# Will this change to a Trainium2 kernel pass its check?

The kernel runs 3 model parts in a row (mamba780, stable3, mt5d) on the 8 cores of one Trainium2 chip. It is written with Tile and Bass and kept as a source tree under src/, which a build step joins into one file. The check builds it, runs it in the instruction-level simulator with the race detector on, and compares the outputs with a reference. The source before the change passes.

## The change

~~~diff
--- a/src/schedule.py
+++ b/src/schedule.py
@@ -40,18 +40,18 @@
     fold.weights(core, s, 1)
     bias.add(2, warm)
     fold.weights(core, s, 2)
-    kt.pump(CHUNK)
     bias.diagonals(m.acts)
     bias_rows = bias.rows()
     cached = stable_plan.Values(core)
-    kt.pump(CHUNK, act_only=True)
+    kt.pump(CHUNK)
     xn = norm.normalized(core, s, y0)
+    kt.pump(4, act_only=True, banks=(0, 1, 6, 7))
+    h = norm.transposed(core, s, xn)
+    kt.pump(1, act_only=True)
+    rows, v = qkv.project(core, s, h, bias_rows)
     kt.pump(2, act_only=True)
-    h = norm.transposed(core, s, xn)
-    rows, v = qkv.project(core, s, h, bias_rows)
-    kt.pump(3, act_only=True)
     turned, prod, own = qkv.turned(core, s, rows)
-    kt.pump(2, act_only=True)
+    kt.pump(4, act_only=True)
     spread = scores.spread_queries(core, s, tab, turned, kt)
     out = stable_plan.Output(core)
     out.load("near")
@@ -81,15 +81,14 @@
     t.load_memory()
     t.load_qkv()
     t.load_memory_weights()
-    t.load_square("o")
     mix.chunk(2, cached)
     mix.group_total(1)
     mix.chunk(3, cached)
     mix.chunk(4, cached)
+    mix.chunk(5, cached)
     mix.group_total(2)
     mix.begin(new, v)
     mix.fold(values.FOLDS[0])
-    mix.chunk(5, cached)
     mix.fold(values.FOLDS[1])
     mix.fold(values.FOLDS[2])
     mixes = oproj.exchange(core, s, mix.out)
@@ -100,14 +99,15 @@
     Warmer(core, 7, "mixes").run(8)
     x2 = oproj.near(core, s, mixes, out, y0)
     stream.hold(x2)
+    t.load_square("o")
     t.load_square("cq")
     Warmer(core, 7, "x2").run(6)
     h, x0 = mt5_norm.first(core, t, x2)
     rows = mt5_self.project(core, t, h)
+    t.load_square("co")
     t.load_gate_up()
-    t.load_square("co")
+    t.load_down()
     out.load("far")
-    t.load_down()
     Warmer(core, 7, "qkv").run(6)
     xs = mt5_self.run(core, t, rows, x0, mask, h_self)
     keys, vals = mt5_memory.exchange(core, t, keys, vals)
--- a/src/stable3/fold.py
+++ b/src/stable3/fold.py
@@ -23,10 +23,10 @@
         nc.vector.tensor_copy(high[:], columns[:])
         nc.vector.scalar_tensor_tensor(low[:], high[:], -1.0, columns[:], op0=ALU.mult, op1=ALU.add)
         self.diag = spare.tile([BLOCK, BLOCKS, 2, BLOCK], BF, name="s_biasdiag")
-        for m in range(BLOCKS):
-            for i, part in enumerate((columns, low)):
-                dst = self.diag[:, m, i, :]
-                nc.vector.tensor_scalar(dst, ident[:BLOCK, :BLOCK], part[:BLOCK, m : m + 1], None, op0=ALU.mult)
+        shape = [BLOCK, BLOCKS, BLOCK]
+        eye = ident[:BLOCK, :BLOCK].unsqueeze(1).to_broadcast(shape)
+        for i, part in enumerate((columns, low)):
+            nc.vector.tensor_tensor(self.diag[:, :, i, :], eye, part[:BLOCK, :].unsqueeze(2).to_broadcast(shape), op=ALU.mult)
     def rows(self):
         core, nc, half = self.core, self.core.nc, WIDTH // 2
         ps = core.arena.bank(4, [c.B, 2, 512], name="s_biasrowps")
--- a/src/stable3/keys.py
+++ b/src/stable3/keys.py
@@ -13,7 +13,7 @@
     def block(self, pair, k):
         i = pair * c.BLOCKS + k
         return self.chunks[i // CHUNK_BLOCKS][:, i % CHUNK_BLOCKS, :]
-    def pump(self, units, act_only=False):
+    def pump(self, units, act_only=False, banks=(0, 1)):
         nc = self.core.nc
         for _ in range(min(units, UNITS - self.done)):
             first = self.done * PER_BANK
@@ -21,7 +21,7 @@
             if at == 0:
                 self.chunks.append(self.keys.transposed_chunk(chunk))
             flat = self.keys.raw[chunk][:].rearrange("p b f -> p (b f)")
-            ps = self.core.arena.bank(self.done % 2, [P, PER_BANK, P], BF, name=f"s_ktps{self.done}")
+            ps = self.core.arena.bank(banks[self.done % len(banks)], [P, PER_BANK, P], BF, name=f"s_ktps{self.done}")
             for j in range(PER_BANK):
                 transpose(self.core, ps[:, j, :], flat[:, (at + j) * P : (at + j + 1) * P])
             dst = self.chunks[chunk][:, at : at + PER_BANK, :]
--- a/src/stable3/softmax.py
+++ b/src/stable3/softmax.py
@@ -8,6 +8,7 @@
         self.core = core
         self.p = t([P, c.B * c.SLO, c.HEADS], BF, name="s_p")
         core.nc.gpsimd.memset(self.p[:], 0.0)
+        self.flat = t([P, c.B * c.SLO], BF, name="s_exp")
         self.part = t([P, c.B], F32, name="s_pmax")
         self.top = t([c.B, c.HEADS], F32, name="s_max")
         self.wide = t([c.B, c.HEADS, c.SHI], F32, name="s_maxwide")
@@ -29,9 +30,10 @@
         nc.tensor.transpose(ps[:], self.wide[bs, :, :].rearrange("b n s -> b (n s)"), core.consts.ident32[bs, bs])
         by_b, cols = self._by_b(g, s), self._cols(g)
         nc.vector.tensor_tensor(by_b, by_b, ps[:].unsqueeze(2).to_broadcast([P, GROUP, c.SLO]), op=ALU.subtract)
+        nc.scalar.activation(self.flat[:, cols], s[:, cols], ACT.Exp, scale=c.SCALE)
         for n in range(c.HEADS):
             rows = slice(n * c.SHI, (n + 1) * c.SHI)
-            nc.scalar.activation(self.p[rows, cols, n], s[rows, cols], ACT.Exp, scale=c.SCALE)
+            nc.vector.tensor_copy(self.p[rows, cols, n], self.flat[rows, cols])
     def _bs(self, g):
         return slice(g * GROUP, (g + 1) * GROUP)
     def _cols(self, g):
~~~

## Review

The change reorders pumps, weight loads and chunk calls, and adds the tile s_exp. What does src/schedule.py hold around the changed lines, and in what order do the phases run?

~~~text
$ cat -n src/schedule.py | sed -n '1,80p'
1	from src.common.consts import Consts
2	from src.common.warm import Warmer
3	from src.mamba780 import layer as mamba
4	from src.mamba780 import outproj as mamba_out
5	from src.mamba780 import plan as mamba_plan
6	from src.mt5d import layer as mt5
7	from src.mt5d import memory as mt5_memory
8	from src.mt5d import norm as mt5_norm
9	from src.mt5d import plan as mt5_plan
10	from src.mt5d import selfattn as mt5_self
11	from src.mt5d.blocks import PAIRS, SLOTS, Heads
12	from src.stable3 import fold, norm, oproj, qkv, scores, softmax, tables, values
13	from src.stable3 import keys as stable_keys
14	from src.stable3 import plan as stable_plan
15	CHUNK = 5
16	def run(core):
17	    nc, stream = core.nc, core.stream
18	    nc.scalar.preload_act_table_set(Consts.LN_EXP)
19	    core.consts = Consts(core)
20	    m = mamba_plan.Weights(core)
21	    m_out = mamba_out.Output(core, m)
22	    s = stable_plan.Weights(core)
23	    for i in range(3):
24	        s.load(i)
25	    kt = stable_keys.Transposer(core)
26	    for i in range(6):
27	        kt.load(i)
28	    s.load_small(core)
29	    t_gains = mt5_plan.Gains(core)
30	    m_out.send(*mamba.front(core, m))
31	    warm = Warmer(core, 0, "fold")
32	    tab = tables.Tables(core, s)
33	    s.small_vectors(core)
34	    t_gains = t_gains.columns(core)
35	    bias = fold.Bias(core, s)
36	    bias.add(0, warm)
37	    fold.weights(core, s, 0, warm)
38	    y0 = m_out.finish()
39	    bias.add(1, warm)
40	    fold.weights(core, s, 1)
41	    bias.add(2, warm)
42	    fold.weights(core, s, 2)
43	    kt.pump(CHUNK)
44	    bias.diagonals(m.acts)
45	    bias_rows = bias.rows()
46	    cached = stable_plan.Values(core)
47	    kt.pump(CHUNK, act_only=True)
48	    xn = norm.normalized(core, s, y0)
49	    kt.pump(2, act_only=True)
50	    h = norm.transposed(core, s, xn)
51	    rows, v = qkv.project(core, s, h, bias_rows)
52	    kt.pump(3, act_only=True)
53	    turned, prod, own = qkv.turned(core, s, rows)
54	    kt.pump(2, act_only=True)
55	    spread = scores.spread_queries(core, s, tab, turned, kt)
56	    out = stable_plan.Output(core)
57	    out.load("near")
58	    own = qkv.own_scores(core, prod, own)
59	    sc, sm = scores.CacheScores(core, s, kt, spread), softmax.Softmax(core, s)
60	    mix = values.Mix(core, s, tab, sm.p)
61	    sc.chunk(CHUNK)
62	    sc.chunk(CHUNK)
63	    sm.row_parts(0, sc.out)
64	    sc.chunk()
65	    sm.row_maximum(0, own, 2)
66	    sc.chunk()
67	    sm.exponents(0, sc.out, 3)
68	    sm.row_parts(1, sc.out)
69	    sc.chunk()
70	    sm.row_maximum(1, own, 2)
71	    sc.chunk()
72	    sm.exponents(1, sc.out, 3)
73	    sm.row_parts(2, sc.out)
74	    mix.group_total(0)
75	    mix.chunk(0, cached)
76	    sm.row_maximum(2, own, 2)
77	    mix.chunk(1, cached)
78	    sm.exponents(2, sc.out, 3)
79	    new = sm.new_weights(own)
80	    t = mt5_plan.Weights(core, t_gains)
~~~

Lines 1 to 80 show pumps at 43, 47, 49, 52 and 54, before spread_queries at 55, and sm.exponents at 67, 72 and 78. What follows from line 80 on: where are load_square and load_down placed?

~~~text
$ cat -n src/schedule.py | sed -n '80,150p'
80	    t = mt5_plan.Weights(core, t_gains)
81	    t.load_memory()
82	    t.load_qkv()
83	    t.load_memory_weights()
84	    t.load_square("o")
85	    mix.chunk(2, cached)
86	    mix.group_total(1)
87	    mix.chunk(3, cached)
88	    mix.chunk(4, cached)
89	    mix.group_total(2)
90	    mix.begin(new, v)
91	    mix.fold(values.FOLDS[0])
92	    mix.chunk(5, cached)
93	    mix.fold(values.FOLDS[1])
94	    mix.fold(values.FOLDS[2])
95	    mixes = oproj.exchange(core, s, mix.out)
96	    memt = mt5_memory.transposed(core, t)
97	    keys, vals = mt5_memory.project(core, t, memt)
98	    mask = mt5_self.causal(core, t)
99	    h_self, h_cross = Heads(core, t, PAIRS, "t_qself"), Heads(core, t, SLOTS, "t_qcross")
100	    Warmer(core, 7, "mixes").run(8)
101	    x2 = oproj.near(core, s, mixes, out, y0)
102	    stream.hold(x2)
103	    t.load_square("cq")
104	    Warmer(core, 7, "x2").run(6)
105	    h, x0 = mt5_norm.first(core, t, x2)
106	    rows = mt5_self.project(core, t, h)
107	    t.load_gate_up()
108	    t.load_square("co")
109	    out.load("far")
110	    t.load_down()
111	    Warmer(core, 7, "qkv").run(6)
112	    xs = mt5_self.run(core, t, rows, x0, mask, h_self)
113	    keys, vals = mt5_memory.exchange(core, t, keys, vals)
114	    xc = mt5.cross_half(core, t, xs, keys, vals, h_cross)
115	    mt5.mlp_half(core, t, xc, oproj.Far(core, s, mixes, out, y0, x2))
~~~

Line 55 hands the key transposer kt to scores.spread_queries after the pumps. How does src/stable3/keys.py split the units and choose the copying engine?

~~~text
$ cat -n src/stable3/keys.py | sed -n '1,60p'
1	from src.common.transpose import transpose
2	from src.common.types import BF, P
3	from src.stable3 import config as c
4	from src.stable3 import plan
5	PER_BANK = 8
6	CHUNK_BLOCKS = plan.CHUNK // 2 * c.BLOCKS
7	UNITS = c.PAIRS * c.BLOCKS // PER_BANK
8	class Transposer:
9	    def __init__(self, core):
10	        self.core, self.keys = core, plan.Keys(core)
11	        self.done, self.chunks = 0, []
12	        self.load = self.keys.load
13	    def block(self, pair, k):
14	        i = pair * c.BLOCKS + k
15	        return self.chunks[i // CHUNK_BLOCKS][:, i % CHUNK_BLOCKS, :]
16	    def pump(self, units, act_only=False):
17	        nc = self.core.nc
18	        for _ in range(min(units, UNITS - self.done)):
19	            first = self.done * PER_BANK
20	            chunk, at = divmod(first, CHUNK_BLOCKS)
21	            if at == 0:
22	                self.chunks.append(self.keys.transposed_chunk(chunk))
23	            flat = self.keys.raw[chunk][:].rearrange("p b f -> p (b f)")
24	            ps = self.core.arena.bank(self.done % 2, [P, PER_BANK, P], BF, name=f"s_ktps{self.done}")
25	            for j in range(PER_BANK):
26	                transpose(self.core, ps[:, j, :], flat[:, (at + j) * P : (at + j + 1) * P])
27	            dst = self.chunks[chunk][:, at : at + PER_BANK, :]
28	            (nc.scalar.copy if act_only or self.done % 5 in (1, 3) else nc.vector.tensor_copy)(dst, ps[:])
29	            self.done += 1
~~~

Lines 6 and 10 of src/stable3/keys.py take CHUNK and Keys from plan. What does src/stable3/plan.py reserve for the keys, and from which places?

~~~text
$ cat -n src/stable3/plan.py | sed -n '1,80p'
1	from src.common import stream, vectors
2	from src.common.types import BF, F32, P
3	from src.common.vectors import rows_of
4	from src.stable3 import config as c
5	CHUNK = 16
6	class Weights:
7	    def __init__(self, core):
8	        self.core, self.width = core, 3 * c.COLS
9	        region = core.arena.region("wqkv")
10	        self.small = core.arena.region("l2")
11	        self.late = core.arena.region("l2b")
12	        self.tiles, self.at = [], {}
13	        for i, (first, count) in enumerate(c.TILES):
14	            blocks = list(range(first, first + count))
15	            blocks += [k + c.KX for k in blocks if k + c.KX < c.KD]
16	            self.at.update({k: (i, n) for n, k in enumerate(blocks)})
17	            size = len(blocks) * self.width
18	            t = region.tile([P, size + 8], BF, name=f"s_wqkv{i}")
19	            core.nc.vector.memset(t[:, size:], 0.0)
20	            self.tiles.append(t)
21	    def load(self, i):
22	        t, (first, count) = self.tiles[i], c.TILES[i]
23	        parts = []
24	        for j, n in enumerate("qkv"):
25	            src = self.core.ins["stable3_w_" + n]
26	            for at, start in ((0, first),) + (((count, first + c.KX),) if first + c.KX < c.KD else ()):
27	                rows = stream.rows_by_block(src[start * P : (start + count) * P, :], P)
28	                dst = t[:, at * self.width : (at + count) * self.width].rearrange("p (k c) -> p k c", k=count)
29	                parts.append((dst[:, :, j * c.COLS : (j + 1) * c.COLS], rows))
30	        self.core.stream.load(t, *parts)
31	    def blocks_of(self, tile):
32	        return [k for k, (i, _) in self.at.items() if i == tile]
33	    def columns(self, k, first, last):
34	        tile, n = self.at[k]
35	        return self.tiles[tile][:, n * self.width + first : n * self.width + last]
36	    def load_small(self, core):
37	        ins, small = core.ins, core.consts.keep
38	        self.rows = small.tile([2 * c.KD, P], BF, name="s_rows")
39	        for i, n in enumerate(("g_a", "b_a")):
40	            stream.small(core, self.rows[i * c.KD : (i + 1) * c.KD, :], rows_of(ins["stable3_" + n]), "gpsimd")
41	        self.angle_row = small.tile([1, 2 * c.HALF], BF, name="s_anglerow")
42	        for i, n in enumerate(("cos", "sin")):
43	            stream.small(core, self.angle_row[:, i * c.HALF : (i + 1) * c.HALF], ins["stable3_" + n][:, :], "gpsimd")
44	    def small_vectors(self, core):
45	        nc, t = core.nc, self.small.tile
46	        ps = vectors.columns(core, self.rows, 6, "s_rowps")
47	        self.gains, self.gains32 = t([P, 2, c.KD], BF, name="s_gains"), t([P, 2, c.KD], F32, name="s_gains32")
48	        for tile in (self.gains, self.gains32):
49	            nc.vector.tensor_copy(tile[:].rearrange("p i k -> p (i k)"), ps[:])
50	        ps = vectors.on_all_partitions(core, self.angle_row, c.B, 6, "s_angleps")
51	        self.angles = t([c.B, 2, c.HALF], F32, name="s_angles")
52	        nc.vector.tensor_copy(self.angles[:].rearrange("b i e -> b (i e)"), ps[:])
53	def cache_view(cache, first, count):
54	    return cache[first : first + count].rearrange("b h (p s) e -> (h p) b (s e)", s=c.SLO)
55	SLOT = CHUNK * c.SLO * c.E * 2
56	class Keys:
57	    def __init__(self, core):
58	        self.core, self.at = core, core.arena.region("kt").at
59	        self.raw = []
60	        for i in range(c.B // CHUNK):
61	            t = core.arena.place(self.at + (i + 1) * SLOT, [P, CHUNK, c.SLO * c.E], BF, f"s_kin{i}")
62	            self.raw.append(t)
63	    def load(self, i):
64	        t = self.raw[i]
65	        self.core.stream.load(t, (t[:], cache_view(self.core.ins["stable3_k_past"], i * CHUNK, CHUNK)))
66	    def transposed_chunk(self, i):
67	        return self.core.arena.place(self.at + i * SLOT, [P, CHUNK // 2 * c.BLOCKS, P], BF, f"s_kt{i}")
68	class Values:
69	    def __init__(self, core):
70	        region = core.arena.region("vc")
71	        self.chunks = []
72	        for i in range(c.B // CHUNK):
73	            if i == c.B // CHUNK - 1:
74	                region = core.arena.region("vlast")
75	            t = region.tile([P, CHUNK, c.SLO * c.E], BF, name=f"s_v{i}")
76	            core.stream.load(t, (t[:], cache_view(core.ins["stable3_v_past"], i * CHUNK, CHUNK)))
77	            self.chunks.append(t)
78	    def block(self, pair, k):
79	        first = pair * 2 % CHUNK
80	        t = self.chunks[pair * 2 // CHUNK]
~~~

Hazards to weigh: the weight loads moved in their queue, and chunk 5 before begin. Lines 80 to 84 of src/schedule.py build mt5_plan.Weights and make four of its load calls before mix.chunk(2) at line 85; mix.chunk(0) and mix.chunk(1) stand earlier, at lines 75 and 77. What does src/mt5d/plan.py reserve for each load?

~~~text
$ cat -n src/mt5d/plan.py | sed -n '1,80p'
1	from src.common import stream, vectors
2	from src.common.types import BF, CORES, P
3	from src.mt5d import config as c
4	class Gains:
5	    def __init__(self, core):
6	        self.rows = core.consts.keep.tile([3 * c.KD, P], BF, name="t_rows")
7	        for i, n in enumerate(("g_a", "g_c", "g_m")):
8	            stream.small(core, self.rows[i * c.KD : (i + 1) * c.KD, :], vectors.rows_of(core.ins["mt5d_" + n]), "gpsimd")
9	    def columns(self, core):
10	        ps = vectors.columns(core, self.rows, 6, "t_rowps")
11	        out = core.consts.keep.tile([P, 3, c.KD], BF, name="t_gains")
12	        core.nc.vector.tensor_copy(out[:].rearrange("p i j -> p (i j)"), ps[:])
13	        return out
14	class Weights:
15	    def __init__(self, core, gains):
16	        self.core = core
17	        self.region, self.mem_side = core.arena.region("tw"), core.arena.region("tm")
18	        self.acts = core.arena.region("l3")
19	        self.w = {}
20	        self.gains = gains
21	    def load_qkv(self):
22	        w = self.w["qkv"] = self.region.tile([P, 3, c.KD, c.COLS], BF, name="t_wqkv")
23	        parts = [(w[:, i, :, :], stream.rows_by_block(self._dram(n), P)) for i, n in enumerate("qkv")]
24	        self.core.stream.load(w, *parts)
25	    def load_memory(self):
26	        load = self.core.stream.load
27	        self.mem = self.region.tile([P, c.MB, c.D], BF, name="t_mem")
28	        load(self.mem, (self.mem[:], self.core.ins["mt5d_mem"].rearrange("(p m) d -> p m d", m=c.MB)))
29	    def load_memory_weights(self):
30	        load = self.core.stream.load
31	        for n in ("ck", "cv"):
32	            w = self.w[n] = self.region.tile([P, c.KD, c.SLOT], BF, name="t_w" + n)
33	            load(w, (w[:], stream.rows_by_block(self._dram(n), P)))
34	    def load_square(self, n):
35	        if n == "co":
36	            w = self.w[n] = self.region.tile([c.SLOT, CORES * c.D], BF, name="t_wco")
37	            src = stream.rows_by_block(self._dram(n), c.SLOT)
38	            self.core.stream.load(w, (w[:].rearrange("p (j c) -> p j c", j=CORES), src))
39	            return
40	        size = c.KD * c.D
41	        w = self.region.tile([P, size + c.PAD], BF, name="t_w" + n)
42	        if n == "cq":
43	            self.core.nc.gpsimd.memset(w[:, size:], 0.0)
44	        self.w[n] = w
45	        dst = w[:, :size].rearrange("p (j c) -> p j c", j=c.KD)
46	        self.core.stream.load(w, (dst, stream.rows_by_block(self._dram(n), P)))
47	    def load_gate_up(self):
48	        load = self.core.stream.load
49	        for n in ("gate", "up"):
50	            w = self.w[n] = self.region.tile([P, c.KD, c.HID], BF, name="t_w" + n)
51	            load(w, (w[:], stream.rows_by_block(self._dram(n), P)))
52	    def load_down(self):
53	        load = self.core.stream.load
54	        w = self.w["down"] = self.region.tile([P, CORES * c.HB, c.COLS], BF, name="t_wdown")
55	        load(w, (w[:], stream.rows_by_block(self._dram("down"), P)))
56	    def _dram(self, n):
57	        return self.core.ins["mt5d_w_" + n][:, :]
~~~

Lines 74 to 94 of src/schedule.py call mix.chunk, group_total, begin and fold. What does src/stable3/values.py hold in PSUM across begin, chunk and fold, and does chunk 5 share a bank with them?

~~~text
$ cat -n src/stable3/values.py | sed -n '1,80p'
1	from src.common.matmul import BankGroup
2	from src.common.types import ACT, ALU, BF, F32, P
3	from src.stable3 import config as c
4	from src.stable3.softmax import GROUP
5	PAIRS_A_CHUNK = 8
6	CHUNKS = c.PAIRS // PAIRS_A_CHUNK
7	FOLDS = (range(0, 3), range(3, 5), range(5, 6))
8	class Mix:
9	    def __init__(self, core, w, tables, p):
10	        nc, t, parts = core.nc, w.late.tile, len(c.PARTS)
11	        self.core, self.tables, self.w = core, tables, w
12	        self.by_pair = p[:].rearrange("p (a c) n -> p a c n", c=c.COMBOS)
13	        self.by_slo = p[:].rearrange("p (b s) n -> p s b n", s=c.SLO)
14	        self.total = core.arena.bank(5, [P, c.B, c.HEADS], name="s_lps")
15	        self.add_total = BankGroup(nc, c.SLO * c.PAIRS * 2 // GROUP + c.HEADS)
16	        self.folded = core.arena.over("s_qspread", [P, c.PAIRS, parts, c.HEADS], BF, name="s_pv")
17	        self.out = t([c.E, c.HEADS, c.B], BF, name="s_mix")
18	    def group_total(self, g):
19	        bs = slice(g * GROUP, (g + 1) * GROUP)
20	        for s in range(c.SLO):
21	            self.add_total(self.total[:, bs, :], self.core.consts.ones[:], self.by_slo[:, s, bs, :])
22	    def begin(self, new, v):
23	        core, nc, t, parts = self.core, self.core.nc, self.w.late.tile, len(c.PARTS)
24	        diag = t([c.B, c.HEADS, c.B], BF, name="s_pdiag")
25	        for n in range(c.HEADS):
26	            nc.vector.tensor_scalar(diag[:, n, :], core.consts.ident[: c.B, : c.B], new[:, n : n + 1], None, op0=ALU.mult)
27	        for n in range(c.HEADS):
28	            self.add_total(self.total[:, :, n], core.consts.ones[: c.B, :], diag[:, n, :])
29	        self.inverse = t([c.E, c.B, c.HEADS], F32, name="s_linv")
30	        nc.scalar.activation(self.inverse[:], self.total[: c.E, :, :], ACT.Ln)
31	        nc.scalar.activation(self.inverse[:], self.inverse[:], ACT.Exp, scale=-1.0)
32	        self.sums = core.arena.bank(0, [P, c.PAIRS, 2, c.HEADS], name="s_ops")
33	        self.add = BankGroup(nc, c.HEADS + len(FOLDS) * parts)
34	        by_b = self.sums[:].rearrange("e a b n -> e (a b) n")
35	        for n in range(c.HEADS):
36	            self.add(by_b[:, :, n], v[:, n * c.E : n * c.E + P], diag[:, n, :])
37	    def chunk(self, i, values):
38	        core, nc, parts = self.core, self.core.nc, len(c.PARTS)
39	        ps = core.arena.bank((4, 7, 2)[i % 3], [P, PAIRS_A_CHUNK, parts, c.HEADS], name=f"s_pvps{i}")
40	        add = BankGroup(nc, PAIRS_A_CHUNK * c.BLOCKS)
41	        first = i * PAIRS_A_CHUNK
42	        pairs = slice(first, first + PAIRS_A_CHUNK)
43	        for j in range(PAIRS_A_CHUNK):
44	            for k in range(c.BLOCKS):
45	                combos = c.combos(k)
46	                add(
47	                    ps[:, j, c.FIRST_PART[k] : c.FIRST_PART[k + 1], :],
48	                    values.block(first + j, k),
49	                    self.by_pair[:, first + j, combos[0] : combos[-1] + 1, :],
50	                )
51	        mask = self.tables.holds[:].unsqueeze(1).unsqueeze(3).to_broadcast([P, PAIRS_A_CHUNK, parts, c.HEADS])
52	        nc.vector.tensor_tensor(self.folded[:, pairs, :, :], ps[:], mask, op=ALU.mult)
53	    def fold(self, chunks):
54	        nc, first, last = self.core.nc, chunks[0] * PAIRS_A_CHUNK, (chunks[-1] + 1) * PAIRS_A_CHUNK
55	        pairs, bs = slice(first, last), slice(2 * first, 2 * last)
56	        for part, (k, combo) in enumerate(c.PARTS):
57	            self.add(self.sums[:, pairs, combo // c.SLO, :], self.tables.fold[:, k, :], self.folded[:, pairs, part, :])
58	        by_b = self.sums[:].rearrange("e a b n -> e (a b) n")
59	        dst = self.out[:].rearrange("e n b -> e b n")[:, bs, :]
60	        nc.vector.tensor_tensor(dst, by_b[: c.E, bs, :], self.inverse[:, bs, :], op=ALU.mult)
~~~

Line 55 of src/schedule.py passes kt to scores. What does src/stable3/scores.py do with kt, and how many units does it pump between reads?

~~~text
$ cat -n src/stable3/scores.py | sed -n '1,80p'
1	from src.common.matmul import BankGroup
2	from src.common.types import ACT, ALU, BF, F32, P
3	from src.stable3 import config as c
4	PAIRS_A_BANK = 16
5	PAIRS_A_CHUNK = 8
6	def spread_queries(core, w, tables, turned, kt):
7	    nc = core.nc
8	    out = w.small.tile([P, len(c.PARTS), c.PAIRS, c.HEADS], BF, name="s_qspread")
9	    for k in range(c.BLOCKS):
10	        if k > 1:
11	            kt.pump(1)
12	        ps = core.arena.bank(2 + k % 3, [P, c.PAIRS, 2, c.HEADS], name=f"s_qsps{k}")
13	        nc.tensor.matmul(ps[:], lhsT=tables.spread_block(k), rhs=turned[:], start=True, stop=True)
14	        for part in range(c.FIRST_PART[k], c.FIRST_PART[k + 1]):
15	            src = ps[:, :, c.PARTS[part][1] // c.SLO, :]
16	            mask = tables.holds[:, part : part + 1]
17	            if part % 2:
18	                nc.scalar.activation(out[:, part, :, :], src, ACT.Copy, scale=mask)
19	            else:
20	                nc.vector.tensor_scalar(out[:, part, :, :], src, mask, None, op0=ALU.mult)
21	    return out
22	class CacheScores:
23	    def __init__(self, core, w, kt, queries):
24	        self.core, self.kt, self.queries = core, kt, queries
25	        self.out = w.small.tile([P, c.B * c.SLO], F32, name="s_s")
26	        self.chunks = 0
27	    def chunk(self, units=0):
28	        pairs = range(self.chunks * PAIRS_A_CHUNK, (self.chunks + 1) * PAIRS_A_CHUNK)
29	        bank = pairs[0] // PAIRS_A_BANK
30	        if pairs[0] % PAIRS_A_BANK == 0:
31	            self.ps = self.core.arena.bank(5 + bank, [P, PAIRS_A_BANK, c.COMBOS, c.HEADS], name=f"s_sps{bank}")
32	            self.add = BankGroup(self.core.nc, PAIRS_A_BANK * c.BLOCKS)
33	        for i, pair in enumerate(pairs):
34	            self.kt.pump((i + 1) * units // len(pairs) - i * units // len(pairs))
35	            for k in range(c.BLOCKS):
36	                combos = c.combos(k)
37	                self.add(
38	                    self.ps[:, pair % PAIRS_A_BANK, combos[0] : combos[-1] + 1, :],
39	                    self.kt.block(pair, k),
40	                    self.queries[:, c.FIRST_PART[k] : c.FIRST_PART[k + 1], pair, :],
41	                )
42	        self.chunks += 1
43	        if pairs[-1] % PAIRS_A_BANK == PAIRS_A_BANK - 1:
44	            self._own_heads(bank)
45	    def _own_heads(self, bank):
46	        nc = self.core.nc
47	        flat = self.ps[:].rearrange("p a c n -> p (a c) n")
48	        cols = slice(bank * PAIRS_A_BANK * c.COMBOS, (bank + 1) * PAIRS_A_BANK * c.COMBOS)
49	        for n in range(c.HEADS):
50	            rows = slice(n * c.SHI, (n + 1) * c.SHI)
51	            (nc.vector.tensor_copy if n % 2 else nc.scalar.copy)(self.out[rows, cols], flat[rows, :, n])
~~~

The pump sum is a new hazard: 5+5+2+3+2 = 17 before, 5+4+1+2+4 = 16 after, at lines 43 to 54. Which constants of src/stable3/config.py set PAIRS and BLOCKS and so UNITS?

~~~text
$ grep -rnE '=|^def|return' src/stable3/config.py
2:B = 96
3:FIRST = P - B
4:D = 2560
5:TWICE = 1024
6:HEADS = 32 // CORES
7:E = 80
8:COLS = HEADS * E
9:KD = 20
10:KX = 12
11:TILES = ((0, 4), (4, 4), (8, 4))
12:HALF = 10
13:SLO = 4
14:SHI = 32
15:PAIRS = B // 2
16:BLOCKS = 5
17:COMBOS = 8
18:SCALE = 0.111803399
19:EPS = 1e-6
20:NEAR = 96
21:FAR = 224
22:X2 = CORES * NEAR
23:PAD = 32
24:def combos(k):
25:    return range(P * k // E, (P * k + P - 1) // E + 1)
26:PARTS = [(k, combo) for k in range(BLOCKS) for combo in combos(k)]
27:FIRST_PART = [sum(len(combos(j)) for j in range(k)) for k in range(BLOCKS + 1)]
~~~

The printed lines show pump calls in src/schedule.py and in src/stable3/scores.py lines 11 and 34, but no complete list. Which lines in the whole of src call pump or use done, and is there a further pump that makes up a missing unit?

~~~text
$ grep -rnE 'pump|\.done|UNITS|CHUNK_BLOCKS' src
src/stable3/scores.py:11:            kt.pump(1)
src/stable3/scores.py:34:            self.kt.pump((i + 1) * units // len(pairs) - i * units // len(pairs))
src/stable3/oproj.py:26:        self.done, self.heads = 0, c.D // c.E
src/stable3/oproj.py:28:        if self.done == 0:
src/stable3/oproj.py:32:        for h in range(self.done, self.done + self.heads // 2):
src/stable3/oproj.py:35:        self.done += self.heads // 2
src/stable3/keys.py:6:CHUNK_BLOCKS = plan.CHUNK // 2 * c.BLOCKS
src/stable3/keys.py:7:UNITS = c.PAIRS * c.BLOCKS // PER_BANK
src/stable3/keys.py:11:        self.done, self.chunks = 0, []
src/stable3/keys.py:15:        return self.chunks[i // CHUNK_BLOCKS][:, i % CHUNK_BLOCKS, :]
src/stable3/keys.py:16:    def pump(self, units, act_only=False):
src/stable3/keys.py:18:        for _ in range(min(units, UNITS - self.done)):
src/stable3/keys.py:19:            first = self.done * PER_BANK
src/stable3/keys.py:20:            chunk, at = divmod(first, CHUNK_BLOCKS)
src/stable3/keys.py:24:            ps = self.core.arena.bank(self.done % 2, [P, PER_BANK, P], BF, name=f"s_ktps{self.done}")
src/stable3/keys.py:28:            (nc.scalar.copy if act_only or self.done % 5 in (1, 3) else nc.vector.tensor_copy)(dst, ps[:])
src/stable3/keys.py:29:            self.done += 1
src/mamba780/inproj.py:30:        self.xg, self.weight, self.blocks, self.done = xg, weight, blocks, 0
src/mamba780/inproj.py:34:        for k in range(self.done, min(self.done + count, c.KD)):
src/mamba780/inproj.py:37:        self.done += count
src/schedule.py:43:    kt.pump(CHUNK)
src/schedule.py:47:    kt.pump(CHUNK, act_only=True)
src/schedule.py:49:    kt.pump(2, act_only=True)
src/schedule.py:52:    kt.pump(3, act_only=True)
src/schedule.py:54:    kt.pump(2, act_only=True)
src/common/matmul.py:3:        self.nc, self.total, self.done = nc, total, 0
src/common/matmul.py:5:        first, self.done = self.done == 0, self.done + 1
src/common/matmul.py:6:        return self.nc.tensor.matmul(out, lhsT=lhsT, rhs=rhs, start=first, stop=self.done == self.total, skip_group_check=True)
~~~

The pump sum is decided by these lines: UNITS = 48 * 5 / 8 = 30; scores pumps 3 + 5 + 5, so 17 + 13 = 30 before and 16 + 13 = 29 after, and no other pump exists. Unit 29, the last of s_kt5, would stay unwritten. The diff also moves the loads of o, co and down, and down now comes ahead of the far output. Which lines read the square weights o, cq and co, and are those reads after the moved loads?

~~~text
$ grep -rnE 'w\["|\.w\[|out\.load|def load|hold\(' src
src/stable3/plan.py:21:    def load(self, i):
src/stable3/plan.py:36:    def load_small(self, core):
src/stable3/plan.py:63:    def load(self, i):
src/stable3/plan.py:89:    def load(self, part):
src/mamba780/vectors.py:18:    def load_heads(self, core, w):
src/schedule.py:57:    out.load("near")
src/schedule.py:102:    stream.hold(x2)
src/schedule.py:109:    out.load("far")
src/common/stream.py:27:    def load(self, tile, *loads):
src/common/stream.py:45:    def hold(self, tile):
src/common/stream.py:52:    def load(self, src):
src/mt5d/selfattn.py:23:    chain(nc, ps[:], [(h[:, j, :], w.w["qkv"][:, :, j, :]) for j in range(c.KD)])
src/mt5d/selfattn.py:28:    core.stream.hold(every)
src/mt5d/selfattn.py:42:    return attention.add_projection(core, w, x, mixed, w.w["o"], PAIRS, 6, "t_x1")
src/mt5d/layer.py:8:    heads.place(attention.project_queries(core, h, w.w["cq"], SLOTS, 1, "t_cqps"))
src/mt5d/layer.py:16:    return attention.add_projection(core, w, x, mixed, w.w["co"], SLOTS, 1, "t_x2")
src/mt5d/mlp.py:12:            chain(nc, dst, [(w.w[n][:, j, m * P : (m + 1) * P], every[:, :, j * c.MINE : (j + 1) * c.MINE]) for j in range(c.KD)])
src/mt5d/mlp.py:28:    chain(nc, ps[:], [(every[:, k * c.T : k * c.T + P], w.w["down"][:, k, :]) for k in range(CORES * c.HB)])
src/mt5d/plan.py:21:    def load_qkv(self):
src/mt5d/plan.py:22:        w = self.w["qkv"] = self.region.tile([P, 3, c.KD, c.COLS], BF, name="t_wqkv")
src/mt5d/plan.py:25:    def load_memory(self):
src/mt5d/plan.py:29:    def load_memory_weights(self):
src/mt5d/plan.py:32:            w = self.w[n] = self.region.tile([P, c.KD, c.SLOT], BF, name="t_w" + n)
src/mt5d/plan.py:34:    def load_square(self, n):
src/mt5d/plan.py:36:            w = self.w[n] = self.region.tile([c.SLOT, CORES * c.D], BF, name="t_wco")
src/mt5d/plan.py:44:        self.w[n] = w
src/mt5d/plan.py:47:    def load_gate_up(self):
src/mt5d/plan.py:50:            w = self.w[n] = self.region.tile([P, c.KD, c.HID], BF, name="t_w" + n)
src/mt5d/plan.py:52:    def load_down(self):
src/mt5d/plan.py:54:        w = self.w["down"] = self.region.tile([P, CORES * c.HB, c.COLS], BF, name="t_wdown")
src/mt5d/memory.py:20:        chain(nc, ps[:], [(w.w["ck"][:, j, :], memt[:, j, cols]) for j in range(c.KD)])
src/mt5d/memory.py:24:        chain(nc, ps[:, m, :], [(memt[:, j, m * P : (m + 1) * P], w.w["cv"][:, j, :]) for j in range(c.KD)])
src/build.py:158:def load(name):
~~~

The three square weights are read after their loads in the new order: o in src/mt5d/selfattn.py line 42, called at line 112, and cq and co in src/mt5d/layer.py. What do the Tile stubs say of a tile read where no write reached, or of bytes another tile released?

~~~text
$ grep -rnE '[Uu]ninit|[Rr]ead before|before (any|a|its) write|no writer|without (a )?(write|writer)|never (been )?(written|wrote)|bad read|valid bytes|owner of' lib/concourse
(library or docs, not printed)
~~~

The grep pointed to timeline_sim.py line 176 and bass_interp_rust.pyi line 453, where a check of uninitialized reads is on by default. Whose bytes does it call uninitialized, when a new tile such as s_kt5 lies over s_kin4: what do the stub lines around 453 say in full?

~~~text
$ cat -n lib/concourse/bass_interp_rust.pyi | sed -n '445,475p'
(library or docs, not printed)
~~~

Lines 461 to 463 of the stub describe a switch of ShadowMemory, on by default: with it on, reading bytes that are unwritten, or whose last writer was another tensor, raises. That fits s_kt5 over s_kin4. The closed sum is decisive: 29 of 30 key units are pumped, and scores reads blocks of the missing unit. Does the run stop at that read?

## Verdict

1. The change moves pumps, weight loads and chunk 5, and rewrites diagonals and exponents.
2. Before: schedule.py pumps 5+5+2+3+2 = 17, scores.py line 11 adds 3 (k = 2, 3, 4), the chunk calls at schedule.py lines 61 and 62 add 5+5: 30 = UNITS (48*5/8). After: 5+4+1+2+4 = 16, plus 13, is 29. The grep over src shows no other pump.
3. Unit 29 would write blocks 32 to 39 of s_kt5. scores.py lines 33 to 41 read all pairs; pair 46 from k = 2 and pair 47 lie there. s_kt5 lies at 5*SLOT, the bytes of s_kin4 (plan.py lines 61 and 67). Nothing writes these blocks through s_kt5; with its check of such reads on, as by default, ShadowMemory raises for bytes that are unwritten or whose last writer was another tensor.
4. Loads: o, cq and co are read after their loads in the new order (selfattn.py line 42, layer.py lines 8 and 16). A stall of the queue was not fully traced.
5. Chunk 5 uses bank 2, not s_ops bank 0 or s_lps bank 5.
6. The missing unit weighs most: a bad read.

Forecast: bad read.

## The check

~~~text
tile_stack_mamba780_stable3_mt5d.py: 44 modules, 1663 lines
E   concourse.bass_interp.WorkerFailure: Worker process crashed during simulation: 1 (exit code 1), 2 (exit code 1), 3 (exit code 1), 4 (exit code 1), 5 (exit code 1), 6 (exit code 1), 7 (exit code 1), 8 (exit code 1)
E   Worker 1 raised RuntimeError: Attempt to read data for sbuf tensor s_kt5_1455 (id: 129) accessed memory that's potentially conflicting with
E     - s_kin4_250 (debug: Some(OpDebugInfo(OpDebugInfoData { op_name: None, tensorizer_id: None, filename: Some("tile_stack_mamba780_stable3_mt5d.py"), lineno: Some(55), bass_funcname: Some("common_arena__Arena.place"), kernel_name: Some("test_tile_stack_mamba780_stable3_mt5d:timed_kernel"), 
E    [len(self.mem_ids) = 208]
E   caused by RuntimeError: in instruction I-4277: OpDebugInfo(OpDebugInfoData { op_name: None, tensorizer_id: None, filename: Some("tile_stack_mamba780_stable3_mt5d.py"), lineno: Some(343), bass_funcname: Some("common_matmul__BankGroup.__call__"), kernel_name: Some("test_tile_stack_mamba780_stable3_mt5d:timed_kernel"), 
E   (The other workers' errors are in this exception's `raised`, and on stderr.)
1 failed
~~~

## Finding the cause

The run stopped as the key count predicted: a matmul of BankGroup read s_kt5 where s_kin4 was the last writer. The pump sum before spread_queries is 16, where 17 stood before the change. Does one more unit between project and turned in src/schedule.py let the check pass?

The message names a read of s_kt5 that found bytes last written through s_kin4, at a matmul issued by BankGroup. src/stable3/plan.py lines 61 and 67 place s_kt5 at 5 * SLOT, where s_kin4 lay. src/stable3/keys.py needs UNITS = 48 * 5 / 8 = 30 units. The change left 5 + 4 + 1 + 2 + 4 = 16 units in src/schedule.py before spread_queries, where 5 + 5 + 2 + 3 + 2 = 17 stood; src/stable3/scores.py adds 3 in spread_queries and 5 + 5 in the first two score chunks. So 29 units ran, and unit 29, which fills blocks 32 to 39 of s_kt5, was never issued. The sixth score chunk reads those blocks for pairs 46 and 47.

~~~diff
--- a/src/schedule.py
+++ b/src/schedule.py
@@ -49,7 +49,7 @@
     h = norm.transposed(core, s, xn)
     kt.pump(1, act_only=True)
     rows, v = qkv.project(core, s, h, bias_rows)
-    kt.pump(2, act_only=True)
+    kt.pump(3, act_only=True)
     turned, prod, own = qkv.turned(core, s, rows)
     kt.pump(4, act_only=True)
     spread = scores.spread_queries(core, s, tab, turned, kt)
~~~

With 5 + 4 + 1 + 3 + 4 = 17 units before spread_queries, the sum is 17 + 3 + 5 + 5 = 30, so unit 29 writes the last eight blocks of s_kt5 before they are read. The check likely passes; the moved loads are the part less fully traced.

~~~text
tile_stack_mamba780_stable3_mt5d.py: 44 modules, 1663 lines
Relative error of output 0 in the simulator: 4.538e-03
Relative error of output 1 in the simulator: 5.563e-03
Relative error of output 2 in the simulator: 8.377e-03
1 passed
~~~

## Why

In src/schedule.py the change left 5+4+1+2+4 = 16 key units before spread_queries, where 5+5+2+3+2 = 17 stood. src/stable3/scores.py adds 3 units in spread_queries and 5+5 in the first two score chunks, so 29 of the 30 units in UNITS were issued. Unit 29, counted from 0, fills blocks 32 to 39 of s_kt5, which the sixth score chunk reads for pairs 46 and 47. s_kt5 is placed on the bytes of s_kin4, and the failing run named a read of s_kt5 in conflict with s_kin4. Changing only kt.pump(2, act_only=True) to 3 made the check pass, which isolates the missing unit. In these versions, the check failed with 29 units pumped and passed with all 30 pumped, before the change and after the patch, although the split between the phases differed.

Read before the verdict: src/schedule.py:1-80, src/schedule.py:80-150, src/stable3/keys.py:1-60, src/stable3/plan.py:1-80, src/mt5d/plan.py:1-80, src/stable3/values.py:1-80, src/stable3/scores.py:1-80, lib/concourse/bass_interp_rust.pyi:445-475.
